# Will this change to a Trainium2 kernel pass its check?

The kernel runs 3 model parts in a row (stable3, qwenmoe, mobilellm) on the 8 cores of one Trainium2 chip. It is written with Tile and Bass and kept as a source tree under src/, which a build step joins into one file. The check builds it, runs it in the instruction-level simulator with the race detector on, and compares the outputs with a reference. The source before the change passes.

## The change

~~~diff
--- a/src/common/stream.py
+++ b/src/common/stream.py
@@ -1,5 +1,5 @@
 from src.common.arena import per_partition
-IN_FLIGHT = 14
+IN_FLIGHT = 8
 class Load:
     def __init__(self, name, shape, dtype, pieces):
         self.name, self.shape, self.dtype, self.pieces = name, shape, dtype, pieces
--- a/src/mobilellm/finish.py
+++ b/src/mobilellm/finish.py
@@ -1,6 +1,5 @@
 from src.common.matmul import keep_warm
 from src.common.section import Section
-from src.common.transpose import to_columns
 from src.mobilellm.config import K, STEP
 def send(k, exchange):
     parts = k.buf("m_parts")
@@ -15,13 +14,12 @@
             mm = nc.tensor.matmul(ps[:].rearrange("p k b -> p (k b)"), k.const.ident, part, start=r == 0, stop=r == 7)
         s.wait("dve", s.mark("pe", mm))
         s.wait("pe", s.mark("dve", nc.vector.tensor_add(yT[:], ps[:], k.buf("m_x3")[:])))
-        by_chunk = y[:].rearrange("b (s p r) -> b s r p", p=128, r=STEP)
+        width = 128 * STEP
         for i in range(K // STEP):
-            rows = k.bank(f"m_rows_ps{i}")
+            rows, lane = k.bank(f"m_rows_ps{i}"), ("dve", "act")[i % 2]
             for r in range(STEP):
-                mm = to_columns(k, rows[:, r, :], yT[:, i * STEP + r, :], 128)
-            lane = ("dve", "act")[i % 2]
+                mm = nc.tensor.matmul(rows[:, :, r], yT[:, i * STEP + r, :], k.const.ident, start=r == 0, stop=r == STEP - 1, skip_group_check=True)
             s.wait(lane, s.mark("pe", mm))
-            s.mark(lane, k.evac(by_chunk[:, i, :, :], rows[:], lane))
+            s.mark(lane, k.evac(y[:, i * width : (i + 1) * width], rows[:].rearrange("b p r -> b (p r)"), lane))
     nc.sync.dma_start(k.outs[2][:, :], y[:])
 
--- a/src/mobilellm/plan.py
+++ b/src/mobilellm/plan.py
@@ -57,7 +57,7 @@
     a.bank("m_gate_ps", (128, FC, BATCH), F32, 7)
     a.bank("m_up_ps", (128, FC, BATCH), F32, 4)
     a.bank("m_y_ps", (128, K, BATCH), F32, 4)
-    a.bank("m_rows_ps", (BATCH, STEP, 128), BF16, 5, 6, 7)
+    a.bank("m_rows_ps", (BATCH, 128, STEP), F32, 5, 6, 7)
 def cache(k, name):
     src = k.ins[f"mobilellm_{name}_past"][:, :, :, :].rearrange("b h (s j) e -> s (b h) (j e)", j=J)
     pieces = []
--- a/src/qwenmoe/gate_up.py
+++ b/src/qwenmoe/gate_up.py
@@ -1,6 +1,7 @@
 from src.common.section import Section
 from src.common.turn import chunk
 from src.common.types import ACT
+from src.qwenmoe.norm import factors
 from src.qwenmoe.config import EXPERTS, K, LOADS, PARTS, TOKENS
 def run(k, x):
     nc, n = k.nc, len(PARTS)
@@ -17,6 +18,8 @@
                 if (j + 1) % per_load == 0:
                     read[name] = s.mark("pe", mm)
                     s.free(w, read[name])
+        if x == 0:
+            s.wait("dve", factors(k, s))
         gate, up, r = k.buf(f"q_gate{x % 2}"), k.buf(f"q_up{x % 2}"), k.buf("q_r")
         factor = [r[:, i : i + 1, :].to_broadcast([128, n, TOKENS]) for i in (EXPERTS, x)]
         s.wait("dve", read["gate"])
--- a/src/qwenmoe/norm.py
+++ b/src/qwenmoe/norm.py
@@ -1,14 +1,11 @@
 from src.common import turn
 from src.common.gains import columns
 from src.common.norms import inverse_root
-from src.common.section import Section
 from src.common.types import ACT, ALU
 from src.qwenmoe.config import EXPERTS, K, STEP, TOKENS, WIDTH
 HALF = WIDTH // 2
 def run(k):
     turn.run(k, "q_xT", k.buf("q_y0"), K, STEP, columns(k, "qwenmoe_g_m"))
-    with Section(k, "q_factors") as s:
-        factors(k, s)
 def factors(k, s):
     nc, y0, sq, stat, r = k.nc, k.buf("q_y0"), k.buf("q_sq"), k.buf("q_stat"), k.buf("q_r")
     lower = s.mark("dve", nc.vector.scalar_tensor_tensor(sq[:, 0:HALF], y0[:, 0:HALF], 1.0, y0[:, 0:HALF], ALU.mult, ALU.mult, accum_out=stat[:, 0:1]))
@@ -20,5 +17,5 @@
     s.wait("pe", s.mark("dve", nc.vector.tensor_scalar(diagonal[:], k.const.ident[0:TOKENS, 0:TOKENS], stat[:, 3:4], None, ALU.mult)))
     s.wait("dve", s.mark("pe", nc.tensor.matmul(ps[:], k.buf("ones32")[0:TOKENS, :], diagonal[:], start=True, stop=True)))
     s.wait("dve", s.mark("dve", k.evac(r[:, EXPERTS, :], ps[:], "dve")))
-    s.mark("dve", nc.vector.tensor_mul(r[:, 0:EXPERTS, :], k.buf("q_gates")[:], r[:, EXPERTS : EXPERTS + 1, :].to_broadcast([128, EXPERTS, TOKENS])))
+    return s.mark("dve", nc.vector.tensor_mul(r[:, 0:EXPERTS, :], k.buf("q_gates")[:], r[:, EXPERTS : EXPERTS + 1, :].to_broadcast([128, EXPERTS, TOKENS])))
 
--- a/src/qwenmoe/plan.py
+++ b/src/qwenmoe/plan.py
@@ -4,11 +4,11 @@
 from src.qwenmoe.config import BANK, BLOCK, BLOCKS, CHUNKS, EXPERTS, K, LOADS, OWN, PARTS, PASS_ON, SPANS, STEP, TOKENS, WIDTH
 def buffers(a):
     a.add("q_gates16", (TOKENS, EXPERTS), BF16, "start", "s_gate_up")
-    a.add("q_gates", (128, EXPERTS, TOKENS), F32, "s_norm", "q_norm")
+    a.add("q_gates", (128, EXPERTS, TOKENS), F32, "s_norm", "q_gate_up")
     a.add("q_y0", (TOKENS, 2560), BF16, "s_hand", "end")
-    a.add("q_sq", (TOKENS, WIDTH), BF16, "q_norm", "q_norm")
-    a.add("q_stat", (TOKENS, 4), F32, "q_norm", "q_norm")
-    a.add("q_diagonal", (TOKENS, TOKENS), F32, "q_norm", "q_norm")
+    a.add("q_sq", (TOKENS, WIDTH), BF16, "q_norm", "q_gate_up")
+    a.add("q_stat", (TOKENS, 4), F32, "q_norm", "q_gate_up")
+    a.add("q_diagonal", (TOKENS, TOKENS), F32, "q_norm", "q_gate_up")
     a.add("q_r", (128, BLOCKS, TOKENS), F32, "q_norm", "q_gate_up")
     turn.buffers(a, "q_xT", K, TOKENS, "q_norm", "q_gate_up")
     for i in range(2):
@@ -23,7 +23,7 @@
     a.add("q_recv2", (TOKENS, WIDTH), BF16, "m_out", "m_finish")
     a.add("q_own", (OWN, WIDTH), BF16, "m_out", "end")
     a.add("q_y1", (TOKENS, WIDTH), BF16, "q_hand", "end")
-    a.bank("q_r_ps", (128, TOKENS), F32, 3)
+    a.bank("q_r_ps", (128, TOKENS), F32, 4)
     a.bank("q_gates_ps", (128, EXPERTS, TOKENS), F32, 5)
     for i, name in enumerate(("gate", "up")):
         a.bank(f"q_{name}_ps", (128, len(PARTS), TOKENS), F32, i, 2 + i, i, 2 + i)
--- a/src/schedule.py
+++ b/src/schedule.py
@@ -33,7 +33,7 @@
     a = Arena(STAGES, RING, LIMIT)
     a.add("consts", (128, 128 + 12 + 512 + 12 + 256), BF16, "start", "end")
     a.add("picks", (96, 12), BF16, "start", "end")
-    a.add("ones32", (128, 128), F32, "start", "q_norm")
+    a.add("ones32", (128, 128), F32, "start", "q_gate_up")
     a.add("one", (128, 1), F32, "start", "end")
     a.add("eps", (128, 1), F32, "start", "end")
     gains.buffers(a)
@@ -73,9 +73,9 @@
         rows = Spread(k, k.buf("q_y0")[:], stream="second")
         load(m_plan.cache(k, "k"))
         load(q_plan.gate_up(k, 0) + q_plan.gate_up(k, 1))
+        s_hand.spread(k, rows)
         for b in range(m_cache.BATCHES):
             m_cache.run(k, b)
-        s_hand.spread(k, rows)
         parts = Spread(k, k.buf("q_recv")[:])
         m_enter.rotation(k)
         q_norm.run(k)
~~~

## Review

The change alters IN_FLIGHT, the m_finish transposes, the place of the q_factors work, two bank declarations (m_rows_ps and q_r_ps), some buffer spans and the place of s_hand.spread. How does src/common/stream.py use IN_FLIGHT, and which engines or semaphores does a load wait on?

~~~text
$ cat -n src/common/stream.py | sed -n '1,29p'
1	from src.common.arena import per_partition
2	IN_FLIGHT = 14
3	class Load:
4	    def __init__(self, name, shape, dtype, pieces):
5	        self.name, self.shape, self.dtype, self.pieces = name, shape, dtype, pieces
6	class Stream:
7	    def __init__(self, k, base, size):
8	        self.k, self.base, self.end, self.at = k, base, base + size, base
9	        self.tiles, self.count = {}, 0
10	        self.sems = [k.tc.alloc_semaphore(f"stream{i}") for i in range(IN_FLIGHT)]
11	    def place(self, size):
12	        size = -(-size // 32) * 32
13	        if self.at + size > self.end:
14	            self.at = self.base
15	        at, self.at = self.at, self.at + size
16	        return at
17	    def tile(self, one):
18	        at = self.place(per_partition(one.shape, one.dtype))
19	        return self.k.sbuf.tile(list(one.shape), one.dtype, name=one.name, offset=at)
20	    def load(self, loads):
21	        for one in loads:
22	            tile = self.tiles[one.name] = self.tile(one)
23	            sem = self.sems[self.count % IN_FLIGHT]
24	            self.count += 1
25	            with self.k.tc.tile_critical(name=f"load_{one.name}", done={(sem, 16 * len(one.pieces)): [tile]}):
26	                for view, src in one.pieces:
27	                    self.k.nc.sync.dma_start(view(tile), src).then_inc(sem, 16)
28	    def __getitem__(self, name):
29	        return self.k.touch(self.tiles[name])
~~~

Lines 10 to 27 of src/common/stream.py showed one semaphore per load, taken modulo IN_FLIGHT, with a done count per load. How does src/common/section.py implement wait, mark and free, and the engines' sections?

~~~text
$ cat -n src/common/section.py | sed -n '1,39p'
1	from src.common.arena import BANK
2	from src.common.types import F32, LANES
3	class Section:
4	    def __init__(self, k, name, banks=()):
5	        self.k, self.name, self.numbers, self.banks = k, name, banks, {}
6	        self.counts, self.seen, self.done, self.freed = {}, {}, {}, set()
7	    def __enter__(self):
8	        self.k.touched, self.k.section = {}, self
9	        self.block = self.k.tc.tile_critical(name=self.name, done=self.done)
10	        self.block.__enter__()
11	        self.banks = {n: self.k.touch(self.k.psum.tile([128, 512], F32, name=f"{self.name}{n}", offset=n * BANK)) for n in self.numbers}
12	        return self
13	    def view(self, n, shape, dtype):
14	        view, size = self.banks[n][0 : shape[0], :], 1
15	        view = view.bitcast(dtype) if dtype != F32 else view
16	        for d in shape[1:]:
17	            size *= d
18	        names = "abcd"[: len(shape) - 1]
19	        return view[:, 0:size].rearrange(f"p ({' '.join(names)}) -> p {' '.join(names)}", **dict(zip(names, shape[1:])))
20	    def mark(self, lane, inst):
21	        inst.then_inc(self.k.lanes[lane], 1)
22	        self.counts[lane] = self.counts.get(lane, 0) + 1
23	        return lane, self.counts[lane]
24	    def wait(self, lane, *marks):
25	        for other, n in marks:
26	            if self.seen.get((lane, other), 0) < n:
27	                getattr(self.k.nc, LANES[lane]).wait_ge(self.k.lanes[other], n)
28	                self.seen[lane, other] = n
29	    def free(self, tile, *marks):
30	        self.freed.add(id(tile))
31	        for lane, n in marks:
32	            self.done.setdefault((self.k.lanes[lane], n), []).append(tile)
33	    def __exit__(self, *error):
34	        if not error[0]:
35	            for lane, n in self.counts.items():
36	                rest = [tile for tile in self.k.touched.values() if id(tile) not in self.freed]
37	                self.done.setdefault((self.k.lanes[lane], n), []).extend(rest)
38	        self.k.touched = self.k.section = None
39	        return self.block.__exit__(*error)
~~~

Lines 20 to 39 of src/common/section.py showed marks counted per section and tiles released at lane counts unless freed earlier. What spans, sizes and banks does src/qwenmoe/plan.py give?

~~~text
$ cat -n src/qwenmoe/plan.py | sed -n '1,49p'
1	from src.common import turn
2	from src.common.stream import Load
3	from src.common.types import BF16, F32
4	from src.qwenmoe.config import BANK, BLOCK, BLOCKS, CHUNKS, EXPERTS, K, LOADS, OWN, PARTS, PASS_ON, SPANS, STEP, TOKENS, WIDTH
5	def buffers(a):
6	    a.add("q_gates16", (TOKENS, EXPERTS), BF16, "start", "s_gate_up")
7	    a.add("q_gates", (128, EXPERTS, TOKENS), F32, "s_norm", "q_norm")
8	    a.add("q_y0", (TOKENS, 2560), BF16, "s_hand", "end")
9	    a.add("q_sq", (TOKENS, WIDTH), BF16, "q_norm", "q_norm")
10	    a.add("q_stat", (TOKENS, 4), F32, "q_norm", "q_norm")
11	    a.add("q_diagonal", (TOKENS, TOKENS), F32, "q_norm", "q_norm")
12	    a.add("q_r", (128, BLOCKS, TOKENS), F32, "q_norm", "q_gate_up")
13	    turn.buffers(a, "q_xT", K, TOKENS, "q_norm", "q_gate_up")
14	    for i in range(2):
15	        a.add(f"q_gate{i}", (128, len(PARTS), TOKENS), F32, "q_gate_up", "q_gate_up")
16	        a.add(f"q_sg{i}", (128, len(PARTS), TOKENS), F32, "q_gate_up", "q_gate_up")
17	        a.add(f"q_up{i}", (128, len(PARTS), TOKENS), F32, "q_gate_up", "q_gate_up")
18	    a.add("q_hidT", (128, len(CHUNKS), TOKENS), BF16, "q_gate_up", "m_out")
19	    a.add("q_twice", (128, len(CHUNKS), TOKENS), BF16, "q_gate_up", "q_down")
20	    a.add("q_part", (TOKENS, PASS_ON), BF16, "q_down", "q_hand")
21	    a.add("q_recv", (TOKENS, PASS_ON), BF16, "start", "q_hand")
22	    a.add("q_rest", (TOKENS, WIDTH), BF16, "q_hand", "m_finish")
23	    a.add("q_recv2", (TOKENS, WIDTH), BF16, "m_out", "m_finish")
24	    a.add("q_own", (OWN, WIDTH), BF16, "m_out", "end")
25	    a.add("q_y1", (TOKENS, WIDTH), BF16, "q_hand", "end")
26	    a.bank("q_r_ps", (128, TOKENS), F32, 3)
27	    a.bank("q_gates_ps", (128, EXPERTS, TOKENS), F32, 5)
28	    for i, name in enumerate(("gate", "up")):
29	        a.bank(f"q_{name}_ps", (128, len(PARTS), TOKENS), F32, i, 2 + i, i, 2 + i)
30	    a.bank("q_first_ps", (TOKENS, BANK), F32, 5, 6, 7)
31	    for n, (bank, span) in enumerate(zip((0, 1, 1, 0, 1), SPANS)):
32	        a.bank(f"q_rest_ps{n}", (TOKENS, span[3]), F32, bank)
33	    a.bank("q_sum_ps", (128, PASS_ON // 128, 12), F32, 0)
34	    a.bank("q_row_ps", (OWN, 512), F32, 0, 1, 0, 1)
35	def gate_up(k, x):
36	    out, n = [], K // LOADS[x]
37	    for name, shared in (("gate", "w_sg"), ("up", "w_su")):
38	        w = k.ins[f"qwenmoe_w_{name}"][x, :, :] if x < EXPERTS else k.ins[f"qwenmoe_{shared}"][:, :]
39	        w = w.rearrange("(p r) f -> p r f", r=STEP)
40	        for s in range(LOADS[x]):
41	            out.append(Load(f"q_{name}{x}_{s}", (128, n, BLOCK), BF16, [(lambda t: t[:], w[:, s * n : (s + 1) * n, :])]))
42	    return out
43	def down(k, name, lo, hi):
44	    out = []
45	    for x, part in CHUNKS:
46	        first, n = PARTS[part]
47	        src = k.ins["qwenmoe_w_down"][x, :, lo:hi] if x < EXPERTS else k.ins["qwenmoe_w_sd"][:, lo:hi]
48	        out.append(Load(f"q_{name}{x}_{part}", (n, hi - lo), BF16, [(lambda t: t[:], src[first : first + n, :])]))
49	    return out
~~~

src/qwenmoe/plan.py lines 7 and 9 to 11 show spans that the change lengthens. What does turn.buffers in src/common declare in the arena?

~~~text
$ grep -rnE '.*' src/common/turn.py
1:from src.common.rows import columns
2:from src.common.section import Section
3:from src.common.transpose import to_columns
4:from src.common.types import ACT, ALU, BF16
5:BANKS = 4
6:FIRST_BANK = 4
7:def buffers(a, name, chunks, tokens, first, last):
8:    for i in range(BANKS):
9:        a.add(f"{name}{i}", (128, chunks // BANKS, tokens), BF16, first, last)
10:        a.bank(f"{name}_ps{i}", (128, chunks // BANKS, tokens), BF16, FIRST_BANK + i)
11:def chunk(k, name, j, chunks):
12:    n = chunks // BANKS
13:    return k.buf(f"{name}{j // n}")[:, j % n, :]
14:def run(k, name, tile, chunks, step, gain, bias=None):
15:    n, tokens = chunks // BANKS, tile.shape[0]
16:    with Section(k, f"{name}_turn") as s:
17:        rows = k.touch(tile)
18:        k.buf("gains")
19:        for i in range(BANKS):
20:            ps, out = k.bank(f"{name}_ps{i}"), k.buf(f"{name}{i}")
21:            for r in range(n):
22:                mm = to_columns(k, ps[:, r, :], rows[:, columns(i * n + r, step)], tokens)
23:            lane = ("dve", "act")[i % 2]
24:            s.wait(lane, s.mark("pe", mm))
25:            for r in range(n):
26:                g, b = (v[:, i * n + r : i * n + r + 1] if v is not None else None for v in (gain, bias))
27:                copy = scaled(k.nc, lane, out[:, r, :], ps[:, r, :], g, b)
28:            s.free(out, s.mark(lane, copy))
29:def scaled(nc, lane, out, in_, g, b):
30:    if lane == "dve":
31:        return nc.vector.tensor_scalar(out, in_, g, b, ALU.mult, *([ALU.add] if b is not None else []))
32:    return nc.scalar.activation(out, in_, ACT.Identity, scale=g, **({"bias": b} if b is not None else {}))
~~~

Lines 7 to 10 of src/common/turn.py put q_xT_ps0 into bank 4, where the change also puts q_r_ps. Which order of touches, matmuls, marks and waits does src/qwenmoe/gate_up.py hold around the point where factors enters?

~~~text
$ cat -n src/qwenmoe/gate_up.py | sed -n '1,33p'
1	from src.common.section import Section
2	from src.common.turn import chunk
3	from src.common.types import ACT
4	from src.qwenmoe.config import EXPERTS, K, LOADS, PARTS, TOKENS
5	def run(k, x):
6	    nc, n = k.nc, len(PARTS)
7	    with Section(k, f"q_gate_up{x}") as s:
8	        sg, per_load = k.buf(f"q_sg{x % 2}"), K // LOADS[x]
9	        hidT, twice = (k.buf(name)[:, x * n : (x + 1) * n, :] for name in ("q_hidT", "q_twice"))
10	        ps, read = {}, {}
11	        for i, name in enumerate(("gate", "up")):
12	            ps[name] = k.bank(f"q_{name}_ps{x}")
13	            for j in range(K):
14	                w = k.stream[f"q_{name}{x}_{j // per_load}"]
15	                for c, (at, _) in enumerate(PARTS):
16	                    mm = nc.tensor.matmul(ps[name][:, c, :], w[:, j % per_load, at : at + 128], chunk(k, "q_xT", j, K), start=j + c == 0, stop=j + c == K + n - 2)
17	                if (j + 1) % per_load == 0:
18	                    read[name] = s.mark("pe", mm)
19	                    s.free(w, read[name])
20	        gate, up, r = k.buf(f"q_gate{x % 2}"), k.buf(f"q_up{x % 2}"), k.buf("q_r")
21	        factor = [r[:, i : i + 1, :].to_broadcast([128, n, TOKENS]) for i in (EXPERTS, x)]
22	        s.wait("dve", read["gate"])
23	        s.wait("act", s.mark("dve", nc.vector.tensor_mul(gate[:], ps["gate"][:], factor[0])))
24	        silu = s.mark("act", nc.scalar.activation(sg[:], gate[:], ACT.Silu))
25	        s.wait("dve", read["up"])
26	        s.wait("dve", s.mark("dve", nc.vector.tensor_mul(up[:], ps["up"][:], factor[1])), silu)
27	        hid = s.mark("dve", nc.vector.tensor_mul(hidT, up[:], sg[:]))
28	        s.wait("pool", hid)
29	        for half in range(2):
30	            to = twice.rearrange("p c (g h i) -> p c g h i", g=4, h=2)[:, :, :, half, :]
31	            copied = s.mark("pool", nc.gpsimd.tensor_copy(to, hidT[:, :, 0:48].rearrange("p c (g i) -> p c g i", g=4)))
32	        s.free(k.buf("q_hidT"), hid, copied)
33	        s.free(k.buf("q_twice"), copied)
~~~

The diff's wait on the returned mark precedes the dve reads at gate_up.py lines 23 and 26. Which instructions, marks and waits does factors in src/qwenmoe/norm.py issue, on which engines?

~~~text
$ cat -n src/qwenmoe/norm.py | sed -n '1,23p'
1	from src.common import turn
2	from src.common.gains import columns
3	from src.common.norms import inverse_root
4	from src.common.section import Section
5	from src.common.types import ACT, ALU
6	from src.qwenmoe.config import EXPERTS, K, STEP, TOKENS, WIDTH
7	HALF = WIDTH // 2
8	def run(k):
9	    turn.run(k, "q_xT", k.buf("q_y0"), K, STEP, columns(k, "qwenmoe_g_m"))
10	    with Section(k, "q_factors") as s:
11	        factors(k, s)
12	def factors(k, s):
13	    nc, y0, sq, stat, r = k.nc, k.buf("q_y0"), k.buf("q_sq"), k.buf("q_stat"), k.buf("q_r")
14	    lower = s.mark("dve", nc.vector.scalar_tensor_tensor(sq[:, 0:HALF], y0[:, 0:HALF], 1.0, y0[:, 0:HALF], ALU.mult, ALU.mult, accum_out=stat[:, 0:1]))
15	    upper = s.mark("act", nc.scalar.activation(sq[:, HALF:], y0[:, HALF:WIDTH], ACT.Square, accum_out=stat[:, 1:2]))
16	    s.wait("dve", lower, upper)
17	    s.wait("act", s.mark("dve", nc.vector.tensor_add(stat[:, 2:3], stat[:, 0:1], stat[:, 1:2])))
18	    s.wait("dve", inverse_root(k, s, stat[:, 3:4], stat[:, 2:3], WIDTH))
19	    diagonal, ps = k.buf("q_diagonal"), k.bank("q_r_ps")
20	    s.wait("pe", s.mark("dve", nc.vector.tensor_scalar(diagonal[:], k.const.ident[0:TOKENS, 0:TOKENS], stat[:, 3:4], None, ALU.mult)))
21	    s.wait("dve", s.mark("pe", nc.tensor.matmul(ps[:], k.buf("ones32")[0:TOKENS, :], diagonal[:], start=True, stop=True)))
22	    s.wait("dve", s.mark("dve", k.evac(r[:, EXPERTS, :], ps[:], "dve")))
23	    s.mark("dve", nc.vector.tensor_mul(r[:, 0:EXPERTS, :], k.buf("q_gates")[:], r[:, EXPERTS : EXPERTS + 1, :].to_broadcast([128, EXPERTS, TOKENS])))
~~~

factors marks run on dve, act and pe and end on dve, with q_r_ps in the bank of q_xT_ps0. What do STEP and BATCH hold in the mobilellm config?

~~~text
$ grep -rnE '.*' src/mobilellm/config.py
1:BATCH = 48
2:WIDTH = 1152
3:K = WIDTH // 128
4:HALVES = ((0, 5), (5, K))
5:STEP = 3
6:SEQS = 12
7:HALF = SEQS // 2
8:KV = 3
9:GROUP = 3
10:HEADS = KV * GROUP
11:E = 64
12:PAST = 192
13:HIDDEN = 384
14:FC = HIDDEN // 128
15:SCALE = 0.125
16:CACHES = SEQS * KV
17:UNITS = CACHES // 2
18:ROW = 64
19:ROWS = ROW + HALF * HEADS
20:S4, J = 48, 4
21:S8 = 2 * S4
22:SPAN = PAST + 1
23:CHUNKS = 6
24:HEAD_PAIRS = [("q", 0), ("q", 128), ("q", 256), ("q", 384), ("q", 448), ("k", 0), ("k", 64)]
25:TURNS = [(0, 0, 4, 0, 2), (1, 0, 4, 1, 2), (1, 4, 1, 8, 1), (0, 5, 1, 9, 1), (1, 5, 2, 10, 1)]
~~~

The config shows BATCH 48 and STEP 3. What do the docs say of tile_critical, its done argument and semaphores shared by several blocks?

~~~text
$ grep -rnE 'tile_critical|done=|zero region|accumulat.*start|start=False|start flag|manual_schedule' docs
(library or docs, not printed)
~~~

The grep pointed to docs/trainium-docs/programming-models/02-tile.md lines 118 to 176, and memories/02-psum.md lines 105 to 139 say start clears the written bits of the whole bank over the quadrants that its matmul writes, so later start=False matmuls overwrite where the bit is still clear. What does the done= contract demand of shared semaphores and their counts?

~~~text
$ cat -n docs/trainium-docs/programming-models/02-tile.md | sed -n '116,192p'
(library or docs, not printed)
~~~

Lines 147 and 157 of 02-tile.md say of semaphores listed in done= that counts run from a section's entry and that an increment (line 174 excepts those from other cores) waits for the previous section's full count, so a reused stream semaphore holds back the later load. Hazard left: the m_finish accumulation group. What exactly does memories/02-psum.md, found earlier at lines 105 to 139, say of written bits for interleaved columns?

~~~text
$ cat -n docs/trainium-docs/memories/02-psum.md | sed -n '103,175p'
(library or docs, not printed)
~~~

02-psum.md lines 111, 112 and 126 to 129 close the m_finish columns. Which shapes, buffers and sections does src/mobilellm/finish.py hold around the changed loop?

~~~text
$ cat -n src/mobilellm/finish.py | sed -n '1,26p'
1	from src.common.matmul import keep_warm
2	from src.common.section import Section
3	from src.common.transpose import to_columns
4	from src.mobilellm.config import K, STEP
5	def send(k, exchange):
6	    parts = k.buf("m_parts")
7	    exchange.send(k.buf("m_part")[:], lambda r: parts[:, r, :, :])
8	def run(k):
9	    keep_warm(k, 5)
10	    with Section(k, "m_finish") as s:
11	        nc, own, parts, yT, y = k.nc, k.buf("m_part"), k.buf("m_parts"), k.buf("m_yT"), k.buf("m_y")
12	        ps = k.bank("m_y_ps")
13	        for r in range(8):
14	            part = (parts[:, r, :, :] if r else own[:]).rearrange("p k b -> p (k b)")
15	            mm = nc.tensor.matmul(ps[:].rearrange("p k b -> p (k b)"), k.const.ident, part, start=r == 0, stop=r == 7)
16	        s.wait("dve", s.mark("pe", mm))
17	        s.wait("pe", s.mark("dve", nc.vector.tensor_add(yT[:], ps[:], k.buf("m_x3")[:])))
18	        by_chunk = y[:].rearrange("b (s p r) -> b s r p", p=128, r=STEP)
19	        for i in range(K // STEP):
20	            rows = k.bank(f"m_rows_ps{i}")
21	            for r in range(STEP):
22	                mm = to_columns(k, rows[:, r, :], yT[:, i * STEP + r, :], 128)
23	            lane = ("dve", "act")[i % 2]
24	            s.wait(lane, s.mark("pe", mm))
25	            s.mark(lane, k.evac(by_chunk[:, i, :, :], rows[:], lane))
26	    nc.sync.dma_start(k.outs[2][:, :], y[:])
~~~

finish.py line 18 gives column 384i+3p+r, as the new view does. Hazard left: bank 4's q_r_ps. How does 02-tile.md, around line 86 of the earlier grep, order a tile placed at an offset after the tiles that used those bytes?

~~~text
$ cat -n docs/trainium-docs/programming-models/02-tile.md | sed -n '62,100p'
(library or docs, not printed)
~~~

Open by weight: the exact arena packing and Tile's collective internals, neither read in full. Does the check bear out that the changed kernel passes?

## Verdict

1. Changed: eight stream semaphores, m_finish matmul transposes, factors inside q_gate_up0, q_r_ps in bank 4, spread before cache.
2. Semaphores: stream.py 23 to 27 reuses one per load. The Tile page says that, for a semaphore listed in done=, values count from section entry and this core's increment waits for the previous section's full count, so the SP queue waits for a load issued earlier; no cycle or mixed wait.
3. m_finish: start at r=0 clears the written bits of the whole bank over the quadrants of 48 partitions; r=1 and 2 then overwrite disjoint columns. This risk weighs most. Column 384i+3p+r matches finish.py line 18, and the lane waits for the last matmul.
4. factors: PE issues its one matmul after the gate and up matmuls, and nothing ahead of it needs q_r. The diff's wait on the returned mark precedes the dve reads at gate_up.py lines 23 and 26. Skipped read waits are covered by the later pe count.
5. Bank 4: q_xT_ps0 is read in the earlier turn section, and Tile makes the first write of a tile placed at an offset wait for the last use of tiles written earlier on its bytes; gate and up use banks 0 to 3.
6. Memory: spans cover the new uses; exact packing is not fully worked out, a small open risk.
7. Spread: collective internals stay unread, likely harmless because the collectives keep their order.

Forecast: passes.

## The check

~~~text
tile_stack_stable3_qwenmoe_mobilellm.py: 43 modules, 1263 lines
Relative error of output 0 in the simulator: 3.004e-03
Relative error of output 1 in the simulator: 4.413e-03
Relative error of output 2 in the simulator: 5.823e-03
1 passed
~~~

## What the pass rests on

The kernel passed with errors 3.0e-3, 4.4e-3 and 5.8e-3 on the three outputs. The wait on the mark that factors returns is new, and both its ends are dve instructions. Does the race detector's stub say how it treats two accesses of one engine?

~~~text
$ grep -rnE 'same engine|same-engine|in.order|pipelin|RAW|write-back|drain|engine' lib/concourse/race_detector.pyi
(library or docs, not printed)
~~~

The race detector's stub was requested just before and is not yet printed. Do the docs say whether back-to-back instructions of the vector engine need a semaphore wait between a write and a read of the same bytes?

~~~text
$ grep -rnE '(same engine|same-engine|one engine|back-to-back).*(race|wait|semaphore|RAW|drain)|race detector' docs
(library or docs, not printed)
~~~

The race detector and doc lines were requested just before and are not yet printed. How does the changed src/qwenmoe/gate_up.py read around the wait on factors, and what stands between it and the first dve reads of q_r?

~~~text
$ cat -n src/qwenmoe/gate_up.py | sed -n '16,36p'
16	                for c, (at, _) in enumerate(PARTS):
17	                    mm = nc.tensor.matmul(ps[name][:, c, :], w[:, j % per_load, at : at + 128], chunk(k, "q_xT", j, K), start=j + c == 0, stop=j + c == K + n - 2)
18	                if (j + 1) % per_load == 0:
19	                    read[name] = s.mark("pe", mm)
20	                    s.free(w, read[name])
21	        if x == 0:
22	            s.wait("dve", factors(k, s))
23	        gate, up, r = k.buf(f"q_gate{x % 2}"), k.buf(f"q_up{x % 2}"), k.buf("q_r")
24	        factor = [r[:, i : i + 1, :].to_broadcast([128, n, TOKENS]) for i in (EXPERTS, x)]
25	        s.wait("dve", read["gate"])
26	        s.wait("act", s.mark("dve", nc.vector.tensor_mul(gate[:], ps["gate"][:], factor[0])))
27	        silu = s.mark("act", nc.scalar.activation(sg[:], gate[:], ACT.Silu))
28	        s.wait("dve", read["up"])
29	        s.wait("dve", s.mark("dve", nc.vector.tensor_mul(up[:], ps["up"][:], factor[1])), silu)
30	        hid = s.mark("dve", nc.vector.tensor_mul(hidT, up[:], sg[:]))
31	        s.wait("pool", hid)
32	        for half in range(2):
33	            to = twice.rearrange("p c (g h i) -> p c g h i", g=4, h=2)[:, :, :, half, :]
34	            copied = s.mark("pool", nc.gpsimd.tensor_copy(to, hidT[:, :, 0:48].rearrange("p c (g i) -> p c g i", g=4)))
35	        s.free(k.buf("q_hidT"), hid, copied)
36	        s.free(k.buf("q_twice"), copied)
~~~

Line 325 of 02-vector-engine.md reports stale reads measured on trn2, with relaxed ordering (the default), in two cases of dve ops in direct succession without a semaphore; it says one dve op in between also removes them, and line 26 is such an op here. The stub did not settle what the detector reports. gate_up.py line 22 is the wait between factors' last dve product and line 29. Does the race detector report the pair once that wait alone is gone?

Line 22 of src/qwenmoe/gate_up.py makes the dve queue wait for the mark of factors' last product, which writes blocks 0 to 2 of q_r. Line 29 then reads block 0 on the same engine. The change put both into one critical section, and Tile adds no waits between the instructions of its body (02-tile.md line 118). The waits at lines 25 and 28 name pe marks already seen by factors, and line 29's own wait for silu comes after its product. Without line 22's wait, nothing should order that write before that read.

~~~diff
--- a/src/qwenmoe/gate_up.py
+++ b/src/qwenmoe/gate_up.py
@@ -19,7 +19,7 @@
                     read[name] = s.mark("pe", mm)
                     s.free(w, read[name])
         if x == 0:
-            s.wait("dve", factors(k, s))
+            factors(k, s)
         gate, up, r = k.buf(f"q_gate{x % 2}"), k.buf(f"q_up{x % 2}"), k.buf("q_r")
         factor = [r[:, i : i + 1, :].to_broadcast([128, n, TOKENS]) for i in (EXPERTS, x)]
         s.wait("dve", read["gate"])
~~~

Data race: the race detector likely raises RaceCondition on q_r in section q_gate_up0, between the dve product that ends factors and the dve product of line 29, which reads block 0 of q_r.

~~~text
tile_stack_stable3_qwenmoe_mobilellm.py: 43 modules, 1263 lines
E   concourse.bass_interp.WorkerRaceCondition: Worker process crashed during simulation: 1 (exit code 1), 2 (exit code 1), 3 (exit code 1), 4 (exit code 1), 5 (exit code 1), 6 (exit code 1), 7 (exit code 1), 8 (exit code 1)
E   Worker 1 raised bass_rust.RaceCondition: Single-core race (core 0)
E   READ(q_r_1013) without proper synchronization with prior op WRITE(q_r_1013) which is DVE instruction #55, but this READ is only synchronized with DVE instructions through #54.
E   Prior Instruction I-1032 : DVE TensorTensor wait:S[lane_dve]>=16 out=[dt.float32@q_r_1013_set:[[384, 128], [1, 288]]] in=[dt.float32@q_gates_299_set:[[288, 128], [1, 288]], dt.float32@q_r_1013_set+288:[[384, 128], [0, 3], [1, 96]]] op=AluOpType.mult  update:S[lane_dve]++1 layer=timed_kernel
E   Current Instruction I-1038 : DVE TensorTensor out=[dt.float32@q_up0_1034_set:[[288, 128], [1, 288]]] in=[dt.float32@q_up_ps0_962_set:[[288, 128], [1, 288]], dt.float32@q_r_1013_set:[[384, 128], [0, 3], [1, 96]]] op=AluOpType.mult  update:S[lane_dve]++1 layer=timed_kernel
E   Prior WRITE AP: PhysicalAccessPattern(ap=[[384, 128], [1, 288]], offset=0, dtype=dt.float32, dynamic_ap_info=None, memref='q_r_1013', memsetref='q_r_1013_set', shape_register=None, bass_ap=None)
E   Current READ AP: PhysicalAccessPattern(ap=[[384, 128], [0, 3], [1, 96]], offset=0, dtype=dt.float32, dynamic_ap_info=None, memref='q_r_1013', memsetref='q_r_1013_set', shape_register=None, bass_ap=None)
E   Shadow view of prior WRITE:924
E   Shadow view of current READ:942
E   Prior Instruction Traceback:
E     File "test_sim_stack_stable3_qwenmoe_mobilellm.py", line 1161, in test_tile_stack_stable3_qwenmoe_mobilellm
E       _rtest()
E     File "test_sim_stack_stable3_qwenmoe_mobilellm.py", line 867, in test_tile_stack_stable3_qwenmoe_mobilellm
E       _ret = tile_stack_stable3_qwenmoe_mobilellm_kernel(tc, ins, outs)
E     File "src/main.py:27, in tile_stack_stable3_qwenmoe_mobilellm_kernel
E       schedule__run(tc, ins, outs)
E     File "src/schedule.py:82, in schedule__run
E       qwenmoe_gate_up__run(k, 0)
E     File "src/qwenmoe/gate_up.py:22, in qwenmoe_gate_up__run
E       qwenmoe_norm__factors(k, s)
E     File "src/qwenmoe/norm.py:20, in qwenmoe_norm__factors
E       return s.mark("dve", nc.vector.tensor_mul(r[:, 0:qwenmoe_config__EXPERTS, :], k.buf("q_gates")[:], r[:, qwenmoe_config__EXPERTS : qwenmoe_config__EXPERTS + 1, :].to_broadcast([128, qwenmoe_config__EXPERTS, qwenmoe_config__TOKENS])))
E   Current Instruction Traceback:
E     File "test_sim_stack_stable3_qwenmoe_mobilellm.py", line 1161, in test_tile_stack_stable3_qwenmoe_mobilellm
E       _rtest()
E     File "test_sim_stack_stable3_qwenmoe_mobilellm.py", line 867, in test_tile_stack_stable3_qwenmoe_mobilellm
E       _ret = tile_stack_stable3_qwenmoe_mobilellm_kernel(tc, ins, outs)
E     File "src/main.py:27, in tile_stack_stable3_qwenmoe_mobilellm_kernel
E       schedule__run(tc, ins, outs)
E     File "src/schedule.py:82, in schedule__run
E       qwenmoe_gate_up__run(k, 0)
E     File "src/qwenmoe/gate_up.py:29, in qwenmoe_gate_up__run
E       s.wait("dve", s.mark("dve", nc.vector.tensor_mul(up[:], ps["up"][:], factor[1])), silu)
E   caused by RuntimeError: in instruction I-1038: OpDebugInfo(OpDebugInfoData { op_name: None, tensorizer_id: None, filename: Some("tile_stack_stable3_qwenmoe_mobilellm.py"), lineno: Some(889), bass_funcname: Some("qwenmoe_gate_up__run"), kernel_name: Some("test_tile_stack_stable3_qwenmoe_mobilellm:timed_kernel"), 
E   (The other workers' errors are in this exception's `raised`, and on stderr.)
1 failed
~~~

## Why

In the changed kernel, factors runs inside section q_gate_up0, so the dve product that writes blocks 0 to 2 of q_r and the dve product at src/qwenmoe/gate_up.py line 29 that reads block 0 share one section. Line 22 there makes dve wait on lane_dve for the mark that factors returns. With that wait alone removed, the run failed with RaceCondition: the read of q_r was synchronized with dve only through instruction 54, while the write was instruction 55. The runs do not isolate the other changes: stream semaphores, m_finish matmuls, bank 4, spans and s_hand.spread. In these runs, that dve write and read of q_r within one section failed without the wait on the write's mark and held with it; the earlier source, with factors in a separate section, also passed.

Read before the verdict: src/common/stream.py:1-29, src/common/section.py:1-39, src/qwenmoe/plan.py:1-49, src/qwenmoe/gate_up.py:1-33, src/qwenmoe/norm.py:1-23, docs/trainium-docs/programming-models/02-tile.md:116-192, docs/trainium-docs/memories/02-psum.md:103-175, src/mobilellm/finish.py:1-26, docs/trainium-docs/programming-models/02-tile.md:62-100.
